# Will this change to a Trainium2 kernel pass its check?

The kernel runs 4 model parts in a row (moonenc, mixerb, ret350, qwenmoe) on the 8 cores of one Trainium2 chip. It is written with Tile and Bass and kept as a source tree under src/, which a build step joins into one file. The check builds it, runs it in the instruction-level simulator with the race detector on, and compares the outputs with a reference. The source before the change passes.

## The change

~~~diff
--- a/src/common/stream.py
+++ b/src/common/stream.py
@@ -7,7 +7,7 @@
     return [(whole, whole[:, w * i : w * i + w], src[:, w * i : w * i + w]) for i in range(n)]
 def columns(whole, src, width):
     return [(whole, whole[:, :, at : at + width], src[:, :, at : at + width]) for at in range(0, whole.shape[2], width)]
-def issue(k, engine, loads, after=None):
+def issue(k, engine, loads, after=None, landed=None):
     at, first = 0, k.streamed
     if after is not None:
         early.take(k, writes=[x for i, (x, _, _) in enumerate(loads) if all(x is not y for y, _, _ in loads[:i])], engine=engine)
@@ -18,7 +18,7 @@
             n += 1
         done = {(k.ring[(first + i) % RING], 16): [loads[at][0]] for i in range(at, n)}
         if after is not None and at == 0:
-            early.take(k, writes=[k.sent[after]], engine=engine)
+            early.take(k, [landed] if landed is not None else (), [k.sent[after]], engine=engine)
         with k.tc.tile_critical(name=f"load{first + at}", done=done):
             for i in range(at, n):
                 engine.dma_start(out=loads[i][1], in_=loads[i][2]).then_inc(k.ring[(first + i) % RING], 16)
--- a/src/mixerb/channels.py
+++ b/src/mixerb/channels.py
@@ -14,7 +14,7 @@
     start(k, t)
     for b in range(NB):
         nc.tensor.matmul(halves(a)[b // 3][:, b % 3], z[:, b * 128 : b * 128 + 128], eye, start=False, stop=False, skip_group_check=True)
-    for n, wait in ((2, (s.dve, 1)), (1, (s.dve, 2)), (1, (s.dve, 3)), (1, (s.dve, 5)), (1, (s.pool, 1))):
+    for n, wait in ((3, (s.dve, 1)), (2, (s.dve, 2)), (2, (s.dve, 3)), (2, (s.dve, 5)), (1, (s.pool, 1))):
         nc.tensor.wait_ge(*wait)
         warm.fill(k, n, 0)
     nc.tensor.wait_ge(s.dve, 6)
@@ -78,20 +78,16 @@
                 lhs, rhs = t["w_c0down"][:, m, b * 128 : b * 128 + 128], t["mhid"][:, m // 6, m % 6]
                 mm = nc.tensor.matmul(outs[j][:, b % 3], lhs, rhs, start=False, stop=m == FB - 1, skip_group_check=True)
         mm.then_inc(s.pe, 1)
-    nc.vector.wait_ge(s.pe, 1)
-    nc.vector.tensor_copy(t["y1T0"], outs[0][:, :, main]).then_inc(s.dve, 1)
-    nc.vector.tensor_copy(t["y1U0"], outs[0][:, :, rest]).then_inc(s.dve, 1)
-    nc.scalar.wait_ge(s.pe, 2)
-    nc.scalar.copy(t["y1T1"], outs[1][:, :, main]).then_inc(s.act, 1)
-    nc.scalar.copy(t["y1U1"], outs[1][:, :, rest]).then_inc(s.act, 1)
     done[s.pe, 2] = [t["mhid"], t["w_c0down"], a.pairs[3][:]]
-    done[s.dve, 1], done[s.dve, 2] = [t["y1T0"]], [t["y1U0"], a.pairs[3][:]]
-    done[s.act, 1], done[s.act, 2] = [t["y1T1"]], [t["y1U1"], a.pairs[3][:]]
+    for j in range(2):
+        nc.scalar.wait_ge(s.pe, j + 1)
+        for i, (n, at) in enumerate((("y1T", main), ("y1U", rest))):
+            nc.scalar.copy(t[f"{n}{j}"], outs[j][:, :, at]).then_inc(s.act, 1)
+            done[s.act, 2 * j + i + 1] = [t[f"{n}{j}"]] + [a.pairs[3][:]] * (i == j == 1)
 def rows(k, s, y, t, done, first):
     nc, a, (pe, act) = k.nc, k.arena, first
     ps = a.bank16(1, 0)[0:OWN, 0 : NB * 128]
-    nc.tensor.wait_ge(y.dve, 2)
-    nc.tensor.wait_ge(y.act, 2)
+    nc.tensor.wait_ge(y.act, 4)
     for n, at in (("y1T", slice(0, MAIN)), ("y1U", slice(MAIN, OWN))):
         for b in range(NB):
             mm = nc.tensor.transpose(ps[at, b * 128 : b * 128 + 128], t[f"{n}{b // 3}"][:, b % 3, :], k.c["ident"])
--- a/src/mixerb/tokens.py
+++ b/src/mixerb/tokens.py
@@ -1,4 +1,4 @@
-from src.common import early
+from src.common import early, warm
 from src.common.types import ACT
 from src.mixerb.config import CH, OWN, TB
 def run(k, s, t):
@@ -16,6 +16,7 @@
             mm.then_inc(s.pe, 1)
             nc.scalar.wait_ge(s.pe, m + 1)
             nc.scalar.activation(t["u"][:, m, :], out, ACT.Gelu_apprx_tanh).then_inc(s.act, 1)
+        warm.fill(k, 2, 3)
         for half in range(2):
             for r in range(4 * half, 4 * half + 4):
                 out = zps[half][:, (r % 4) * CH : (r % 4) * CH + CH]
@@ -24,6 +25,7 @@
                         nc.tensor.wait_ge(s.act, m + 1)
                     mm = nc.tensor.matmul(out, t["w_td0"][:, m, r, :], t["u"][:, m, :], start=r % 4 == 0 and m == 0, stop=m == TB - 1, skip_group_check=True)
             mm.then_inc(s.pe, 1)
+        warm.fill(k, 2, 3).then_inc(s.pe, 1)
         nc.vector.wait_ge(s.pe, 4)
         nc.vector.tensor_copy(t["z"][:, 0 : 4 * CH], zps[0]).then_inc(s.dve, 1)
         nc.scalar.wait_ge(s.pe, 5)
@@ -31,6 +33,7 @@
         done[s.pe, 3] = [t["b_tu0"], t["w_tu0"], t["h_all"], k.c["ident"]]
         done[s.act, 3] = [t["u"], a.pairs[0][:], a.pairs[2][:]]
         done[s.pe, 5] = [t["u"], t["w_td0"], *(p[:] for p in a.pairs[0:3])]
+        done[s.pe, 6] = [k.c["zeros"], a.pairs[3][:]]
         done[s.dve, 1] = [t["z"], a.pairs[1][:]]
         done[s.act, 4] = [t["z"], a.pairs[1][:]]
 
--- a/src/moonenc/run.py
+++ b/src/moonenc/run.py
@@ -25,7 +25,7 @@
 def rest(k, t, w, i, done, fillers):
     early.take(k, [k.c["minus_half"]], [k.c["mv"]])
     out = output.emit(k, k.ticks[0], t, w, done, fillers)
-    ready = normed.emit(k, k.ticks[1], t, out, t["gain"][:, 1, i, :], done, (k.ticks[0].pe, 2), (3, 0, 2, 1), beside=lambda: ffn.start(k, t, i))
+    ready = normed.emit(k, k.ticks[1], t, out, t["gain"][:, 1, i, :], done, (k.ticks[0].pe, 2), (4, 0, 3, 2), beside=lambda: ffn.start(k, t, i))
     return ffn.emit(k, k.ticks[2], t, w, i, done, ready), (k.ticks[2].pe, 4)
 def layer_to_layer(k, t, w, w_next, fillers):
     with ticks.section(k, "encoder") as done:
--- a/src/qwenmoe/attention.py
+++ b/src/qwenmoe/attention.py
@@ -10,6 +10,8 @@
     nc, a = k.nc, k.arena
     ps = [a.bank(i // 2, i % 2)[:, 0 : 128 * (u + 1)] for i, (_, u) in enumerate(UNITS)]
     flips = [a.bank16(*at)[:, 0 : 128 * (u + 1)].rearrange("p (c q) -> p c q", q=128) for at, (_, u) in zip(((2, 0), (2, 1), (0, 0), (0, 1)), UNITS)]
+    project.values(k, j, t, 0)
+    project.keep(k, j, t, 0)
     nc.tensor.wait_ge(j.dve, 25)
     for i, (h, u) in enumerate(UNITS):
         scores(nc, k, t, ps[i], h, u).then_inc(s.pe, 1)
@@ -18,13 +20,11 @@
         total, rstd, bias = t["qsum"][:, i : i + 1], t["qrs"][:, u : u + 1], t["nm"][:, 4 + i : 5 + i]
         nc.gpsimd.wait_ge(s.dve, i + 1)
         nc.gpsimd.tensor_tensor(bias, t["nm"][:, i : i + 1], rstd, op=ALU.mult).then_inc(s.pool, 1)
-        if i == 3:
-            project.keep(k, j, t, 0)
         nc.scalar.wait_ge(s.pool, i + 1)
         nc.scalar.activation(p(t, i), ps[i], ACT.Exp, bias=bias, scale=rstd, accum_out=total).then_inc(s.act, 1)
+    project.values(k, j, t, 1)
     project.keep(k, j, t, 1)
     for u in range(2):
-        project.values(k, j, t, u)
         for i in (2 * u, 2 * u + 1):
             norm(nc, s, t, i)
             flip(nc, k, s, t, flips, i)
--- a/src/ret350/rows.py
+++ b/src/ret350/rows.py
@@ -4,8 +4,8 @@
 def emit(k, s, y, t, y1T, done):
     nc, a = k.nc, k.arena
     sq, ps, each = t["sq"], a.bank(0, 0)[0:1, 0:OWN], NB // 2
-    for j, ready in enumerate((y.dve, y.act)):
-        nc.vector.wait_ge(ready, 1)
+    for j in range(2):
+        nc.vector.wait_ge(y.act, 2 * j + 1)
         nc.vector.tensor_tensor(sq[:, each * j : each * j + each], y1T[j], y1T[j], op=ALU.mult).then_inc(s.dve, 1)
     nc.tensor.wait_ge(s.dve, 2)
     for b in range(RB):
--- a/src/schedule.py
+++ b/src/schedule.py
@@ -58,7 +58,7 @@
         moonenc_load.tables(k, me)
         ret350_load.gaps(k, rt)
         warm.run(k, 11, 3)
-        stream.issue(k, nc.sync, l0[6:], after="qkv0")
+        stream.issue(k, nc.sync, l0[6:], after="qkv0", landed=layers[0]["qkv_all"])
         moonenc_load.biases(k, me)
         columns.load(k, nc.sync, k.rows_of_columns)
         columns.load_own(k, nc.sync, k.rows_of_columns[columns.ROWS - 1 : columns.ROWS], k.ins["mixerb_b_td0"], own)
~~~

## Review

The change touches several places, among them stream loads, channel mixing copies, token warm fills, attention projection order and retention rows. In the attention file, what order do values, keep, scores and norm have on each engine before the change?

~~~text
$ cat -n src/qwenmoe/attention.py | sed -n '1,80p'
1	from src.common import transposes
2	from src.common.types import ACT, ALU, AX
3	from src.qwenmoe import project
4	from src.qwenmoe.config import HEADS
5	UNITS = [(h, u) for u in range(2) for h in range(HEADS)]
6	P_READY = (6, 8, 12, 14)
7	FLIPPED = (5, 6, 8, 9)
8	MIXED = ((10, 7), (18, 10))
9	def emit(k, s, j, t, done):
10	    nc, a = k.nc, k.arena
11	    ps = [a.bank(i // 2, i % 2)[:, 0 : 128 * (u + 1)] for i, (_, u) in enumerate(UNITS)]
12	    flips = [a.bank16(*at)[:, 0 : 128 * (u + 1)].rearrange("p (c q) -> p c q", q=128) for at, (_, u) in zip(((2, 0), (2, 1), (0, 0), (0, 1)), UNITS)]
13	    nc.tensor.wait_ge(j.dve, 25)
14	    for i, (h, u) in enumerate(UNITS):
15	        scores(nc, k, t, ps[i], h, u).then_inc(s.pe, 1)
16	        nc.vector.wait_ge(s.pe, i + 1)
17	        nc.vector.tensor_reduce(t["nm"][:, i : i + 1], ps[i], axis=AX.X, op=ALU.max, negate=True).then_inc(s.dve, 1)
18	        total, rstd, bias = t["qsum"][:, i : i + 1], t["qrs"][:, u : u + 1], t["nm"][:, 4 + i : 5 + i]
19	        nc.gpsimd.wait_ge(s.dve, i + 1)
20	        nc.gpsimd.tensor_tensor(bias, t["nm"][:, i : i + 1], rstd, op=ALU.mult).then_inc(s.pool, 1)
21	        if i == 3:
22	            project.keep(k, j, t, 0)
23	        nc.scalar.wait_ge(s.pool, i + 1)
24	        nc.scalar.activation(p(t, i), ps[i], ACT.Exp, bias=bias, scale=rstd, accum_out=total).then_inc(s.act, 1)
25	    project.keep(k, j, t, 1)
26	    for u in range(2):
27	        project.values(k, j, t, u)
28	        for i in (2 * u, 2 * u + 1):
29	            norm(nc, s, t, i)
30	            flip(nc, k, s, t, flips, i)
31	        for i in (2 * u, 2 * u + 1):
32	            copy(nc, s, t, flips, i)
33	        nc.tensor.wait_ge(j.act, 7 + u)
34	        mix(nc, a, s, t, u)
35	        nc.scalar.wait_ge(s.pe, MIXED[u][1])
36	        nc.scalar.copy(t[f"mix{u}"], a.bank(3, u)[:, 0 : HEADS * 128]).then_inc(s.act, 1)
37	    done[s.act, 5] = [t["mix0"]]
38	    done[s.pool, 4] = [t["nm"], t["qrs"]]
39	    done[s.act, 6] = [t["nm"], t["qrs"], t["p"], t["qsum"], t["mix1"], *(x[:] for x in a.pairs)]
40	    done[s.pe, 10] = [*(t[n] for n in ("qq", "qk2", "mask", "p", "p0", "p1", "qv")), k.c["ident"], *(x[:] for x in a.pairs)]
41	    done[s.dve, 18] = [*(t[n] for n in ("nm", "qsum", "p", "p0", "p1")), *(x[:] for x in a.pairs)]
42	def p(t, i):
43	    return t["p"][:, i, 0 : 128 * (i // 2 + 1)]
44	def scores(nc, k, t, ps, h, u):
45	    rows, n = slice(64 * h, 64 * h + 64), 128 * (u + 1)
46	    for half in range(2):
47	        q, key = t["qq"][rows, half, u * 128 : u * 128 + 128], t["qk2"][rows, half, 0:n]
48	        nc.tensor.matmul(ps, q, key, start=half == 0, stop=False, skip_group_check=True)
49	    return nc.tensor.matmul(ps[:, n - 128 : n], k.c["ident"], t["mask"], start=False, stop=True, skip_group_check=True)
50	def norm(nc, s, t, i):
51	    total = t["qsum"][:, i : i + 1]
52	    nc.vector.wait_ge(s.act, i + 1)
53	    nc.vector.reciprocal(total, total).then_inc(s.dve, 1)
54	    nc.vector.wait_ge(s.dve, P_READY[i] - 1)
55	    nc.vector.tensor_scalar(p(t, i), p(t, i), total, None, op0=ALU.mult).then_inc(s.dve, 1)
56	def flip(nc, k, s, t, flips, i):
57	    nc.tensor.wait_ge(s.dve, P_READY[i])
58	    transposes.blocks(nc, flips[i], p(t, i), k.c["ident"], 128).then_inc(s.pe, 1)
59	def copy(nc, s, t, flips, i):
60	    h, u = UNITS[i]
61	    nc.vector.wait_ge(s.pe, FLIPPED[i])
62	    nc.vector.tensor_copy(t["p0"][:, h, u * 128 : u * 128 + 128], flips[i][:, 0, :]).then_inc(s.dve, 1)
63	    if u == 1:
64	        nc.vector.tensor_copy(t["p1"][:, h, :], flips[i][:, 1, :]).then_inc(s.dve, 1)
65	def mix(nc, a, s, t, u):
66	    nc.tensor.wait_ge(s.dve, MIXED[u][0])
67	    for h in range(HEADS):
68	        out, cols = a.bank(3, u)[:, 128 * h : 128 * h + 128], slice(128 * h, 128 * h + 128)
69	        parts = [(t["qv"][:, 0, cols], t["p0"][:, h, u * 128 : u * 128 + 128])] + [(t["qv"][:, 1, cols], t["p1"][:, h, :])] * u
70	        for i, (v, pT) in enumerate(parts):
71	            mm = nc.tensor.matmul(out, v, pT, start=h == 0 and i == 0, stop=i == u, skip_group_check=True)
72	    mm.then_inc(s.pe, 1)
~~~

The attention file shows keep(0) issued by the call at line 22 inside the loop and values(u) at line 27 after the Exp loop, with mix writing banks of pair 3. What do project.values and project.keep do, on which engine, into which bank and with which counters?

~~~text
$ cat -n src/qwenmoe/project.py | sed -n '1,80p'
1	from src.common import columns, split
2	from src.common.types import ACT, ALU
3	from src.qwenmoe.config import COLS, NB, OWN, TOKENS
4	ON_ACT = (2, 5, 8, 11, 13, 15)
5	def emit(k, s, t, done):
6	    nc, a, gain = k.nc, k.arena, columns.of(k, "q_a")
7	    src = t["n_all"].rearrange("p r (b t) -> p b r t", b=NB)
8	    rstd, inverse, rest = (t["qrow_all"][:, w].rearrange("p r f -> p (r f)") for w in range(3))
9	    spread, by_token = a.bank(0, 0)[:, 0:TOKENS], a.bank(0, 1)[:, 0:2]
10	    ready, counts = [], [0, 0]
11	    for b in range(2 * NB):
12	        act = b in ON_ACT
13	        dst, x, g = t["hv"][:, b].rearrange("p (r t) -> p r t", t=OWN), src[:, b % NB], gain[:, b : b + 1]
14	        if act:
15	            nc.scalar.activation(dst, x, ACT.Copy, scale=g).then_inc(s.act, 1)
16	        else:
17	            nc.vector.tensor_scalar(dst, x, g, None, op0=ALU.mult).then_inc(s.dve, 1)
18	        counts[act] += 1
19	        ready.append((s.act if act else s.dve, counts[act]))
20	    for b in range(2 * NB):
21	        if b == NB:
22	            split.spread(k, spread, rstd, rest)
23	            for u in range(2):
24	                at = slice(128 * u, 128 * u + 128)
25	                mm = split.column(k, by_token[:, u : u + 1], rstd[:, at], rest[:, at], u == 0)
26	            mm.then_inc(s.pe, 1)
27	        nc.tensor.wait_ge(*ready[b])
28	        for half in range(2):
29	            lhs = t["wq"][:, b, 128 * half : 128 * half + 128]
30	            nc.tensor.matmul(a.bank(2, half)[:, 0:TOKENS], lhs, t["hv"][:, b, :], start=b == 0, stop=False)
31	    for half in range(2):
32	        mm = nc.tensor.matmul(a.bank(2, half)[:, 0:TOKENS], t["b_qk"][:, 0, half, :], inverse, start=False, stop=True)
33	    mm.then_inc(s.pe, 1)
34	    for half in range(2):
35	        out = a.bank(1, half)[:, 0:TOKENS]
36	        for b in range(NB):
37	            lhs = t["wf_k"][:, b, 128 * half : 128 * half + 128]
38	            nc.tensor.matmul(out.rearrange("p (r t) -> p r t", t=OWN), lhs, src[:, b], start=b == 0, stop=False)
39	        mm = nc.tensor.matmul(out, t["b_qk"][:, 1, half, :], inverse, start=False, stop=True)
40	    mm.then_inc(s.pe, 1)
41	    nc.vector.wait_ge(s.pe, 1)
42	    for n in ("qcos", "qsin"):
43	        nc.vector.tensor_tensor(t[n + "_k"], t[n], spread, op=ALU.mult).then_inc(s.dve, 1)
44	    nc.vector.tensor_copy(t["qrs"], by_token).then_inc(s.dve, 1)
45	    turn(nc, s, t, a.bank(2), t["qq"], (t["qcos_s"], t["qsin_s"]), 2, 13)
46	    turn(nc, s, t, a.bank(1), t["qk2"], (t["qcos_k"], t["qsin_k"]), 3, 19)
47	    done[s.pe, 3] = [t["wf_k"], t["wq"], t["b_qk"]]
48	    done[s.pe, 5] = [*(t[n] for n in ("n_all", "raw_v", "hv", "b_v", "qrow_all")), k.c["ones"], *(p[:] for p in a.pairs)]
49	    done[s.act, 8] = [t["n_all"], t["hv"], k.c["cols"], t["qv"], t["qrs"], a.pairs[3][:]]
50	    names = ("n_all", "qk2", "qq", "qcos", "qsin", "qcos_s", "qsin_s", "qcos_k", "qsin_k", "qrs", "qta", "qtb", "hv")
51	    done[s.dve, 25] = [*(t[n] for n in names), k.c["cols"], *(a.pairs[i][:] for i in (0, 1, 2))]
52	def values(k, s, t, u):
53	    ps, at = k.arena.bank(3, u)[:, 0:COLS], slice(u * 128, u * 128 + 128)
54	    k.nc.tensor.matmul(ps, t["qrow_all"][:, 1].rearrange("p r f -> p (r f)")[:, at], t["b_v"], start=True, stop=False)
55	    for b in range(2 * NB):
56	        mm = k.nc.tensor.matmul(ps, t["hv"][:, b, at], t["raw_v"][:, b, :], start=False, stop=b == 2 * NB - 1)
57	    mm.then_inc(s.pe, 1)
58	def keep(k, s, t, u):
59	    k.nc.scalar.wait_ge(s.pe, 4 + u)
60	    k.nc.scalar.activation(t["qv"][:, u, :], k.arena.bank(3, u)[:, 0:COLS], ACT.Copy, scale=t["qrs"][:, u : u + 1]).then_inc(s.act, 1)
61	def turn(nc, s, t, ps, out, tables, pe, dve):
62	    c, sn = tables
63	    nc.vector.wait_ge(s.pe, pe)
64	    for half, last in ((0, ALU.subtract), (1, ALU.add)):
65	        nc.vector.wait_ge(s.dve, dve + 3 * half)
66	        nc.vector.tensor_tensor(t["qta"], ps[:, half, 0:TOKENS], c, op=ALU.mult).then_inc(s.dve, 1)
67	        nc.vector.tensor_tensor(t["qtb"], ps[:, 1 - half, 0:TOKENS], sn, op=ALU.mult).then_inc(s.dve, 1)
68	        nc.vector.wait_ge(s.dve, dve + 3 * half + 2)
69	        nc.vector.tensor_tensor(out[:, half, :], t["qta"], t["qtb"], op=last).then_inc(s.dve, 1)
~~~

The project file shows values(u) on the tensor engine raising s.pe to 4 and 5 in bank(3,u), and keep(u) on the scalar engine waiting s.pe 4+u while reading qrs, which the vector engine writes at line 44 without keep waiting on s.dve. Hazards to settle: qrs read in keep(0), bank(3,0), warm.fill counts and banks, and y.act counts. In src/mixerb/tokens.py the change inserts two fills. Which counts, banks and waits does the tensor engine have there before the change, and what does the section release?

~~~text
$ cat -n src/mixerb/tokens.py | sed -n '1,50p'
1	from src.common import early
2	from src.common.types import ACT
3	from src.mixerb.config import CH, OWN, TB
4	def run(k, s, t):
5	    nc, a = k.nc, k.arena
6	    ups, zps = a.bank(0, 0)[:, 0 : TB * CH], [a.bank(1, half)[0:OWN, 0 : 4 * CH] for half in range(2)]
7	    done = {}
8	    with k.tc.tile_critical(name="mixer_tokens", done=done):
9	        early.take(k, [t["w_tu0"], t["w_td0"], t["b_tu0"]])
10	        for m in range(TB):
11	            out = a.bank(m // 2 * 2, m % 2)[:, 0:CH]
12	            pick = k.c["ident"][0:TB, m : m + 1].to_broadcast([TB, CH])
13	            nc.tensor.matmul(out, t["b_tu0"], pick, start=True, stop=False)
14	            for r in range(8):
15	                mm = nc.tensor.matmul(out, t["w_tu0"][:, r, m * 128 : m * 128 + 128], t["h_all"][:, r, :], start=False, stop=r == 7)
16	            mm.then_inc(s.pe, 1)
17	            nc.scalar.wait_ge(s.pe, m + 1)
18	            nc.scalar.activation(t["u"][:, m, :], out, ACT.Gelu_apprx_tanh).then_inc(s.act, 1)
19	        for half in range(2):
20	            for r in range(4 * half, 4 * half + 4):
21	                out = zps[half][:, (r % 4) * CH : (r % 4) * CH + CH]
22	                for m in range(TB):
23	                    if r == 0:
24	                        nc.tensor.wait_ge(s.act, m + 1)
25	                    mm = nc.tensor.matmul(out, t["w_td0"][:, m, r, :], t["u"][:, m, :], start=r % 4 == 0 and m == 0, stop=m == TB - 1, skip_group_check=True)
26	            mm.then_inc(s.pe, 1)
27	        nc.vector.wait_ge(s.pe, 4)
28	        nc.vector.tensor_copy(t["z"][:, 0 : 4 * CH], zps[0]).then_inc(s.dve, 1)
29	        nc.scalar.wait_ge(s.pe, 5)
30	        nc.scalar.copy(t["z"][:, 4 * CH : 8 * CH], zps[1]).then_inc(s.act, 1)
31	        done[s.pe, 3] = [t["b_tu0"], t["w_tu0"], t["h_all"], k.c["ident"]]
32	        done[s.act, 3] = [t["u"], a.pairs[0][:], a.pairs[2][:]]
33	        done[s.pe, 5] = [t["u"], t["w_td0"], *(p[:] for p in a.pairs[0:3])]
34	        done[s.dve, 1] = [t["z"], a.pairs[1][:]]
35	        done[s.act, 4] = [t["z"], a.pairs[1][:]]
~~~

Tokens shows a tensor count of 5 before the change. Project.emit lines 22 and 25 call split.spread and split.column, whose text has not been shown. Do the split helpers put any wait on the tensor engine that would order qrs before keep(0)?

~~~text
$ cat -n src/common/split.py | sed -n '1,30p'
1	from src.common.types import ALU
2	def halve(k, s, x, hi, lo, dve):
3	    nc = k.nc
4	    nc.vector.tensor_copy(hi, x).then_inc(s.dve, 1)
5	    nc.vector.wait_ge(s.dve, dve + 1)
6	    nc.vector.tensor_tensor(lo, x, hi, op=ALU.subtract).then_inc(s.dve, 1)
7	def column(k, out, hi, lo, start):
8	    one = k.c["ones"][0:1, 0:1]
9	    k.nc.tensor.matmul(out, hi, one, start=start, stop=False, skip_group_check=True)
10	    return k.nc.tensor.matmul(out, lo, one, start=False, stop=True, skip_group_check=True)
11	def spread(k, out, hi, lo):
12	    ones = k.c["ones"][0:1, :]
13	    k.nc.tensor.matmul(out, ones, hi, start=True, stop=False)
14	    return k.nc.tensor.matmul(out, ones, lo, start=False, stop=True)
~~~

Split.spread and split.column hold matmuls without a wait, so they do not order qrs. The retention file src/ret350/rows.py waits on both y.dve and y.act before the change. What else there uses the y counters or relies on the vector engine having written y1T0?

~~~text
$ cat -n src/ret350/rows.py | sed -n '1,50p'
1	from src.common import split
2	from src.common.types import ALU
3	from src.ret350.config import EPS_RMS, NB, OWN, RB, WIDTH
4	def emit(k, s, y, t, y1T, done):
5	    nc, a = k.nc, k.arena
6	    sq, ps, each = t["sq"], a.bank(0, 0)[0:1, 0:OWN], NB // 2
7	    for j, ready in enumerate((y.dve, y.act)):
8	        nc.vector.wait_ge(ready, 1)
9	        nc.vector.tensor_tensor(sq[:, each * j : each * j + each], y1T[j], y1T[j], op=ALU.mult).then_inc(s.dve, 1)
10	    nc.tensor.wait_ge(s.dve, 2)
11	    for b in range(RB):
12	        mm = nc.tensor.matmul(ps, k.c["ones"][:, 0:1], sq[:, b % NB, :], start=b == 0, stop=b == RB - 1)
13	    mm.then_inc(s.pe, 1)
14	    nc.vector.wait_ge(s.pe, 1)
15	    nc.vector.tensor_scalar(t["ms32"], ps, 1 / WIDTH, EPS_RMS, op0=ALU.mult, op1=ALU.add).then_inc(s.dve, 1)
16	    nc.vector.wait_ge(s.dve, 3)
17	    split.halve(k, s, t["ms32"], t["ms"][:, 0], t["ms"][:, 1], 3)
18	    done[s.pe, 1] = [t["sq"], k.c["ones"], a.pairs[0][:]]
19	    done[s.dve, 5] = [t["sq"], t["ms32"], t["ms"], a.pairs[0][:]]
~~~

The part of channels.py after line 80 was not shown beyond the changed lines. Which counts do rows and the release of y1U use there?

~~~text
$ cat -n src/mixerb/channels.py | sed -n '80,115p'
80	        mm.then_inc(s.pe, 1)
81	    nc.vector.wait_ge(s.pe, 1)
82	    nc.vector.tensor_copy(t["y1T0"], outs[0][:, :, main]).then_inc(s.dve, 1)
83	    nc.vector.tensor_copy(t["y1U0"], outs[0][:, :, rest]).then_inc(s.dve, 1)
84	    nc.scalar.wait_ge(s.pe, 2)
85	    nc.scalar.copy(t["y1T1"], outs[1][:, :, main]).then_inc(s.act, 1)
86	    nc.scalar.copy(t["y1U1"], outs[1][:, :, rest]).then_inc(s.act, 1)
87	    done[s.pe, 2] = [t["mhid"], t["w_c0down"], a.pairs[3][:]]
88	    done[s.dve, 1], done[s.dve, 2] = [t["y1T0"]], [t["y1U0"], a.pairs[3][:]]
89	    done[s.act, 1], done[s.act, 2] = [t["y1T1"]], [t["y1U1"], a.pairs[3][:]]
90	def rows(k, s, y, t, done, first):
91	    nc, a, (pe, act) = k.nc, k.arena, first
92	    ps = a.bank16(1, 0)[0:OWN, 0 : NB * 128]
93	    nc.tensor.wait_ge(y.dve, 2)
94	    nc.tensor.wait_ge(y.act, 2)
95	    for n, at in (("y1T", slice(0, MAIN)), ("y1U", slice(MAIN, OWN))):
96	        for b in range(NB):
97	            mm = nc.tensor.transpose(ps[at, b * 128 : b * 128 + 128], t[f"{n}{b // 3}"][:, b % 3, :], k.c["ident"])
98	    mm.then_inc(s.pe, 1)
99	    nc.scalar.wait_ge(s.pe, pe + 1)
100	    nc.scalar.copy(t["y1"], ps).then_inc(s.act, 1)
101	    done[s.pe, pe + 1] = [t["y1U0"], t["y1U1"], k.c["ident"], a.pairs[1][:]]
102	    done[s.act, act + 1] = [t["y1"], a.pairs[1][:]]
~~~

Channels.rows and ret350 rows showed no further y count. Which tick set does each section of the kernel use, and which one serves mixerb.down?

~~~text
$ grep -rnE 'ticks\[|ticks\.section|"qrow_all"|"b_v"' src
src/qwenmoe/config.py:15:SPLIT |= {"qwenmoe_" + n: (_ALL,) for n in ("b_q", "b_k", "b_v")}
src/qwenmoe/project.py:8:    rstd, inverse, rest = (t["qrow_all"][:, w].rearrange("p r f -> p (r f)") for w in range(3))
src/qwenmoe/project.py:48:    done[s.pe, 5] = [*(t[n] for n in ("n_all", "raw_v", "hv", "b_v", "qrow_all")), k.c["ones"], *(p[:] for p in a.pairs)]
src/qwenmoe/project.py:54:    k.nc.tensor.matmul(ps, t["qrow_all"][:, 1].rearrange("p r f -> p (r f)")[:, at], t["b_v"], start=True, stop=False)
src/qwenmoe/plan.py:5:    ("b_v", [1, COLS], BF16),
src/qwenmoe/plan.py:55:    t |= a.pack(arena.TABLES_RET350, arena.SLOT_A, [("qrow_all", [1, 3, 8, OWN], BF16)])
src/qwenmoe/run.py:4:    rows.emit(k, k.ticks[1], t, x, done)
src/qwenmoe/run.py:8:    exchange.gather(k, "nr", t["qrow_all"], t["qrow"].rearrange("p w f -> p (w f)"), "R p (w f) -> S p w R f", sizes={"w": 3})
src/qwenmoe/run.py:13:    with ticks.section(k, "qwen_heads") as done:
src/qwenmoe/run.py:14:        project.emit(k, k.ticks[2], t, done)
src/qwenmoe/run.py:15:        attention.emit(k, k.ticks[4], k.ticks[2], t, done)
src/qwenmoe/run.py:19:    output.run(k, k.ticks[2], t)
src/qwenmoe/load.py:9:    nc.sync.dma_start(out=t["b_v"], in_=ins["qwenmoe_b_v"].rearrange("(o n) -> o n", o=1))
src/mixerb/run.py:10:    tokens.run(k, k.ticks[1], t)
src/mixerb/run.py:13:    channels.normed(k, k.ticks[2], t, done)
src/mixerb/run.py:15:    channels.up(k, k.ticks[0], k.ticks[2], t, done)
src/mixerb/run.py:17:    channels.down(k, k.ticks[1], k.ticks[0], t, done)
src/mixerb/run.py:19:    channels.rows(k, k.ticks[0], k.ticks[1], t, done, first=(4, 4))
src/schedule.py:37:    landing += [qw["n_all"], qw["qrow_all"], qw["mix0_all"], qw["mix1_all"], qw["y3_0_all"], qw["y3_1_all"], k.res, *k.rows]
src/schedule.py:84:        with ticks.section(k, "encoder_mixer") as done:
src/schedule.py:87:            mixerb_rows.emit(k, k.ticks[4], mx, y0, ready, done)
src/schedule.py:100:        with ticks.section(k, "mixer_ret") as done:
src/schedule.py:102:            ret350_load.fold_rows(k, k.ticks[3], rt, ("w_k", "w_q", "w_v"), done)
src/schedule.py:119:        with ticks.section(k, "ret_down") as done:
src/schedule.py:120:            qwenmoe_load.fold_k(k, k.ticks[3], qw, done)
src/schedule.py:124:        with ticks.section(k, "qwen_rows") as done:
src/ret350/run.py:4:    rows.emit(k, k.ticks[4], k.ticks[1], t, y1T, done)
src/ret350/run.py:10:    with ticks.section(k, "ret_fold") as done:
src/ret350/run.py:11:        load.fold_rows(k, k.ticks[3], t, ("w_g",), done)
src/ret350/run.py:14:    with ticks.section(k, "ret_head") as done:
src/ret350/run.py:15:        head.emit(k, k.ticks[2], t, done)
src/ret350/run.py:17:        mix.emit(k, k.ticks[4], k.ticks[2], t, done)
src/ret350/run.py:23:    ffn.up(k, k.ticks[1], t, y1T)
src/ret350/run.py:25:    ffn.down(k, k.ticks[2], t, done)
src/ret350/run.py:27:    ffn.rows(k, k.ticks[0], t, done)
src/moonenc/run.py:9:    with ticks.section(k, "encoder_start") as done:
src/moonenc/run.py:10:        ready = normed.emit(k, k.ticks[0], t, t["x16"], t["gain"][:, 0, 0, :], done, fillers=(5, 0, 0, 1), rows=t["gain_rows"])
src/moonenc/run.py:11:        qkv.emit(k, k.ticks[1], t, w, done, ready)
src/moonenc/run.py:20:    with ticks.section(k, "head") as done:
src/moonenc/run.py:21:        turn.emit(k, k.ticks[0], t, w, done)
(47 lines in all)
~~~

The tick list showed ret350 rows with ticks[4] and ticks[1] as y, and mixerb.down on ticks[1]. Project.emit and attention.emit stand back to back in run.py lines 14 and 15 in one section. The qrs order in project.emit depends on how many hv blocks stand on the vector engine, which needs NB from src/qwenmoe/config.py. Which values do NB, OWN, TOKENS, COLS and HEADS have there?

~~~text
$ grep -rnE 'NB|OWN|TOKENS|COLS|HEADS' src/qwenmoe/config.py
1:TOKENS = 256
4:OWN = 32
5:HEADS = 2
8:COLS = 256
9:NB = 8
~~~

NB is 8. The warm helper file src/common/warm.py has not been seen, and the second fill call inserted in tokens uses its return value. Which bank and columns does fill write for pair 3, and does it return an instruction?

~~~text
$ cat -n src/common/warm.py | sed -n '1,12p'
1	def run(k, count, pair, half=1):
2	    with k.tc.tile_critical(name="warm", done={(k.warm, 1): [k.c["zeros"], k.arena.pairs[pair][:]]}):
3	        fill(k, count, pair, half).then_inc(k.warm, 1)
4	def fill(k, count, pair, half=1):
5	    moving = k.c["zeros"].unsqueeze(1).to_broadcast([128, 4, 128])
6	    out = k.arena.bank(pair, half).rearrange("p (a b) -> p a b", a=4)
7	    for i in range(count):
8	        mm = k.nc.tensor.matmul(out, k.c["zeros"], moving, start=True, stop=True)
9	    return mm
~~~

Warm.fill returns its last matmul and, with half at its default, writes bank(pair,1). The open hazard that likely fires is the read of qrs without keep waiting on s.dve. What does the check print for the changed kernel?

## Verdict

1. The change moves values(0) and keep(0) ahead of nc.tensor.wait_ge(j.dve, 25), adds fills, moves the two vector copies of down to the scalar engine and adds a read of qkv_all on sync.
2. qrs: vector writes it at project.py line 44, after ten hv blocks, qcos_k and qsin_k, so as count 13. keep reads it on scalar (line 60) and waits for s.pe 4+u. Before, values(0) stood behind wait 25 on the tensor engine, and keep(0) inherited that order. Now the tensor engine has waited in project.emit for at most vector count 10; split.py adds no wait. Nothing orders write and read. This weighs most and likely fires: a data race.
3. Bank(3,0): mix(0) still waits for j.act 7, and keep(0) waits for values(0), so no cycle shows.
4. Down: run.py passes ticks[1]; tensor waits y.act 4, ret350 rows waits 1 and 3, in scalar order. Closed.
5. Fills: warm.fill writes bank(3,1) in tokens; vector and scalar wait for counts 4 and 5, reached in order; done lists 6 with pair 3. Closed.

Forecast: data race.

## The check

~~~text
tile_stack_moonenc_mixerb_ret350_qwenmoe.py: 49 modules, 1984 lines
E   concourse.bass_interp.WorkerRaceCondition: Worker process crashed during simulation: 1 (exit code 1), 2 (exit code 1), 3 (exit code 1), 4 (exit code 1), 5 (exit code 1), 6 (exit code 1), 7 (exit code 1), 8 (exit code 1)
E   Worker 1 raised bass_rust.RaceCondition: Single-core race (core 0)
E   READ(timed_kernel/qrs_254) without proper synchronization with prior op WRITE(timed_kernel/qrs_254) which is DVE instruction #241, but this READ is only synchronized with DVE instructions through #238.
E   Prior Instruction I-5177 : DVE TensorCopy out=[dt.float32@timed_kernel/qrs_254_set:[[2, 128], [1, 2]]] in=[dt.float32@pair0_set+512:[[1024, 128], [1, 2]]]  update:S[dve2]++1 layer=timed_kernel
E   Current Instruction I-5218 : ACT Activation wait:S[DVE_88]>=50 out=[dt.bfloat16@timed_kernel/qv_260_set:[[512, 128], [1, 256]]] in=[dt.float32@pair3_set:[[1024, 128], [1, 256]], 0, dt.float32@timed_kernel/qrs_254_set:[[2, 128], [1, 1]], 0] func=ActivationFunctionType.Copy  update:S[act2]++1 layer=timed_kernel
E   Prior WRITE AP: PhysicalAccessPattern(ap=[[2, 128], [1, 2]], offset=0, dtype=dt.float32, dynamic_ap_info=None, memref='timed_kernel/qrs_254', memsetref='timed_kernel/qrs_254_set', shape_register=None, bass_ap=None)
E   Current READ AP: PhysicalAccessPattern(ap=[[2, 128], [1, 1]], offset=0, dtype=dt.float32, dynamic_ap_info=None, memref='timed_kernel/qrs_254', memsetref='timed_kernel/qrs_254_set', shape_register=None, bass_ap=None)
E   Shadow view of prior WRITE:1909
E   Shadow view of current READ:1948
E   Prior Instruction Traceback:
E     File "test_sim_stack_moonenc_mixerb_ret350_qwenmoe.py", line 1161, in test_tile_stack_moonenc_mixerb_ret350_qwenmoe
E       _rtest()
E     File "test_sim_stack_moonenc_mixerb_ret350_qwenmoe.py", line 867, in test_tile_stack_moonenc_mixerb_ret350_qwenmoe
E       _ret = tile_stack_moonenc_mixerb_ret350_qwenmoe_kernel(tc, ins, outs)
E     File "src/main.py:8, in tile_stack_moonenc_mixerb_ret350_qwenmoe_kernel
E       schedule__run(tc, ins, outs)
E     File "src/schedule.py:137, in schedule__run
E       qwenmoe_run__attend(k, qw)
E     File "src/qwenmoe/run.py:14, in qwenmoe_run__attend
E       qwenmoe_project__emit(k, k.ticks[2], t, done)
E     File "src/qwenmoe/project.py:44, in qwenmoe_project__emit
E       nc.vector.tensor_copy(t["qrs"], by_token).then_inc(s.dve, 1)
E   Current Instruction Traceback:
E     File "test_sim_stack_moonenc_mixerb_ret350_qwenmoe.py", line 1161, in test_tile_stack_moonenc_mixerb_ret350_qwenmoe
E       _rtest()
E     File "test_sim_stack_moonenc_mixerb_ret350_qwenmoe.py", line 867, in test_tile_stack_moonenc_mixerb_ret350_qwenmoe
E       _ret = tile_stack_moonenc_mixerb_ret350_qwenmoe_kernel(tc, ins, outs)
E     File "src/main.py:8, in tile_stack_moonenc_mixerb_ret350_qwenmoe_kernel
E       schedule__run(tc, ins, outs)
E     File "src/schedule.py:137, in schedule__run
E       qwenmoe_run__attend(k, qw)
E     File "src/qwenmoe/run.py:15, in qwenmoe_run__attend
E       qwenmoe_attention__emit(k, k.ticks[4], k.ticks[2], t, done)
E     File "src/qwenmoe/attention.py:14, in qwenmoe_attention__emit
E       qwenmoe_project__keep(k, j, t, 0)
E     File "src/qwenmoe/project.py:60, in qwenmoe_project__keep
E       k.nc.scalar.activation(t["qv"][:, u, :], k.arena.bank(3, u)[:, 0:qwenmoe_config__COLS], common_types__ACT.Copy, scale=t["qrs"][:, u : u + 1]).then_inc(s.act, 1)
E   caused by RuntimeError: in instruction I-5218: OpDebugInfo(OpDebugInfoData { op_name: None, tensorizer_id: None, filename: Some("tile_stack_moonenc_mixerb_ret350_qwenmoe.py"), lineno: Some(1168), bass_funcname: Some("qwenmoe_project__keep"), kernel_name: Some("test_tile_stack_moonenc_mixerb_ret350_qwenmoe:timed_kernel"), 
E   (The other workers' errors are in this exception's `raised`, and on stderr.)
1 failed
~~~

## Finding the cause

The check printed a RaceCondition: the READ of qrs in keep at src/qwenmoe/project.py line 60 against the WRITE at line 44, vector instruction 241, with order known through 238 alone. The open question is whether a wait of the scalar engine in keep for count 13 of the vector ticks closes the race without another one surfacing.

The message names the READ of qrs by the scalar Activation of keep (src/qwenmoe/project.py line 60, called from src/qwenmoe/attention.py line 14) against the WRITE at project.py line 44, vector instruction 241; the reader knows the vector engine through 238. In project.emit ten hv blocks raise the vector count to 10, qcos_k and qsin_k to 12, and qrs to 13, which fits 238 plus 3. keep waits for s.pe 4 + u. Before the change values(0) followed nc.tensor.wait_ge(j.dve, 25), so that count carried the order. The change put values(0) and keep(0) ahead of that wait, where the tensor engine has waited for at most vector count 10.

~~~diff
--- a/src/qwenmoe/project.py
+++ b/src/qwenmoe/project.py
@@ -56,6 +56,7 @@
         mm = k.nc.tensor.matmul(ps, t["hv"][:, b, at], t["raw_v"][:, b, :], start=False, stop=b == 2 * NB - 1)
     mm.then_inc(s.pe, 1)
 def keep(k, s, t, u):
+    k.nc.scalar.wait_ge(s.dve, 13)
     k.nc.scalar.wait_ge(s.pe, 4 + u)
     k.nc.scalar.activation(t["qv"][:, u, :], k.arena.bank(3, u)[:, 0:COLS], ACT.Copy, scale=t["qrs"][:, u : u + 1]).then_inc(s.act, 1)
 def turn(nc, s, t, ps, out, tables, pe, dve):
~~~

The race on qrs likely goes away, since scalar now waits for vector count 13, which is raised by the write itself and depends on tensor count 1 of project.emit, ahead of values(0). No cycle shows in the lines read, so the check likely passes with the early values and keep retained.

~~~text
tile_stack_moonenc_mixerb_ret350_qwenmoe.py: 49 modules, 1985 lines
Relative error of output 0 in the simulator: 4.362e-03
Relative error of output 1 in the simulator: 5.190e-03
Relative error of output 2 in the simulator: 7.404e-03
Relative error of output 3 in the simulator: 8.104e-03
1 passed
~~~

## Why

In src/qwenmoe/project.py, vector writes qrs at line 44 as count 13; on scalar, keep reads it after a wait for s.pe 4 + u. The change to src/qwenmoe/attention.py put values(0) ahead of the tensor wait for j.dve 25, so s.pe 4 no longer carried that write. It also took keep(0) from behind scalar's waits for s.pool 1 to 3, a second path from later vector work; the runs do not separate the two. The check raised RaceCondition on qrs: write 241, read ordered through 238. The passing run added one line, a scalar wait for s.dve 13 in keep.

Here keep(0)'s read of qrs held behind the earlier tensor and pool waits together, or behind scalar's own wait for count 13, and failed with none of these.

Read before the verdict: src/qwenmoe/attention.py:1-80, src/qwenmoe/project.py:1-80, src/mixerb/tokens.py:1-50, src/common/split.py:1-30, src/ret350/rows.py:1-50, src/mixerb/channels.py:80-115, src/common/warm.py:1-12.
